# Will this change to a Trainium2 kernel pass its check?

The kernel runs 3 model parts in a row (pe, gru, lumina) on the 8 cores of one Trainium2 chip. It is written with Tile and Bass and kept as a source tree under src/, which a build step joins into one file. The check builds it, runs it in the instruction-level simulator with the race detector on, and compares the outputs with a reference. The source before the change passes.

## The change

~~~diff
--- a/src/common/lanes.py
+++ b/src/common/lanes.py
@@ -1,12 +1,13 @@
 from contextlib import contextmanager
-ENGINES = ("tensor", "vector", "scalar", "gpsimd")
+ENGINES = ("tensor", "vector", "scalar", "gpsimd", "sync")
 class Lanes:
     def __init__(self, kit, name):
         self.kit, self.name = kit, name
-        self.sems = {e: kit.tc.alloc_semaphore(f"{name}_{e}") for e in ENGINES}
+        self.sems = {e: kit.tc.alloc_semaphore(f"{name}_{e}") for e in ENGINES[:4]}
         self.count = dict.fromkeys(ENGINES, 0)
         self.seen = {(a, b): 0 for a in ENGINES for b in ENGINES}
         self.last, self.unmarked = {}, {e: set() for e in ENGINES}
+        self.extra = []
     @contextmanager
     def section(self):
         done = {}
@@ -15,6 +16,8 @@
             for tensor, marks in self.last.items():
                 for engine, n in marks.items():
                     done.setdefault((self.sems[engine], n), []).append(self.kit.arena.placed[tensor][:])
+            for key, tile in self.extra:
+                done.setdefault(key, []).append(tile[:])
             assert not any(self.unmarked.values()), f"unmarked at the end: {self.unmarked}"
     def _waits(self, engine, after):
         need = {}
@@ -52,6 +55,10 @@
     def pool(self, method, *args, after=(), mark=True, **kwargs):
         after = [*after, ("gpsimd", self.count["gpsimd"])]
         return self._emit("gpsimd", method, after, mark, (), args, kwargs)
+    def sp(self, method, *args, after=(), **kwargs):
+        for other, n in self._waits("sync", after):
+            self.kit.nc.sync.wait_ge(self.sems[other], n)
+        return getattr(self.kit.nc.sync, method)(*args, **kwargs)
     def group(self, out, pairs, after=(), **kwargs):
         pairs = list(pairs)
         for i, (lhsT, rhs) in enumerate(pairs):
--- a/src/common/stream.py
+++ b/src/common/stream.py
@@ -16,6 +16,15 @@
         with self.kit.tc.tile_critical(name=f"load{self.n}", done={(sem, 16): [tile[:]] for sem in sems}):
             for sem, (out, src) in zip(sems, pieces):
                 queue.dma_start(out=out, in_=src).then_inc(sem, 16)
+    def load_in(self, L, items, after):
+        n = 0
+        for tile, parts in items:
+            for part in parts:
+                for out, src in _pieces(*part):
+                    sem = self.ring[n]
+                    n += 1
+                    L.sp("dma_start", out=out, in_=src, after=after).then_inc(sem, 16)
+                    L.extra.append(((sem, 16), tile))
 def _pieces(out, src):
     if len(out.shape) < 3:
         return [(out, src)]
--- a/src/lumina/front.py
+++ b/src/lumina/front.py
@@ -3,7 +3,7 @@
 from src.common.warm import warm
 from src.gru import outputs as gru_outputs
 from src.gru.config import SEQ
-from src.lumina import attention, heads
+from src.lumina import attention, heads, load, modulate
 from src.lumina.config import DH, HEADS, KD, KX, OWN, SPLIT, T, TT
 class Front:
     def __init__(self, kit):
@@ -26,10 +26,13 @@
     kit.exchange.gather(lu.nall[:], kit.gru.n[:].rearrange("p k t -> p (k t)"), "R p c -> S p R c", hold=True)
 def run(kit):
     f = Front(kit)
+    gains, late = modulate.gains(f.L), load.late_weights(kit)
     with f.L.section():
         tail = gru_outputs.other_steps(f.L, kit, [f.psum[:, 3], f.psum[:, 4]])
         warm(f.L, f.psum[:, 5], kit.lumina.wqkv[:, 0, 0:512], 6)
+        gains()
         heads.shape_input(f)
+        kit.stream.load_in(f.L, late, [f.ready[0]])
         heads.project(f)
         heads.rotate_and_root(f)
         heads.norm_and_turn(f)
--- a/src/lumina/modulate.py
+++ b/src/lumina/modulate.py
@@ -1,33 +1,44 @@
-from src.common.matmul import accumulate
 from src.common.names import ACTF, ALU, BF, F32, P
 from src.lumina.config import KD, MOD_TILES, MODS
-def silu_of_condition(kit):
-    nc, lu, arena = kit.nc, kit.lumina, kit.arena
-    lu.cols.turn(nc, arena.bank("lu_modbank", [P, 1024], BF), kit.const.ident)
-    cond = lu.cols.cols_of("cond")
-    work = arena.tile("lu_silu", [P, 3, KD], F32)
-    a, b, s = (work[:, i, :] for i in range(3))
-    nc.vector.tensor_scalar_min(a, cond, 0.0)
-    nc.vector.tensor_scalar_max(b, cond, 0.0)
-    nc.scalar.activation(out=a, in_=a, func=ACTF.Exp)
-    nc.scalar.activation(out=b, in_=b, func=ACTF.Exp, scale=-1.0)
-    nc.vector.tensor_tensor(out=b, in0=a, in1=b, op=ALU.add)
-    nc.vector.reciprocal(b, b)
-    nc.vector.tensor_tensor(out=s, in0=a, in1=b, op=ALU.mult)
-    lu.silu = arena.tile("lu_silub", [P, KD], BF)
-    nc.vector.tensor_tensor(out=lu.silu[:], in0=s, in1=cond, op=ALU.mult)
-def modulate(kit):
-    nc, lu, arena = kit.nc, kit.lumina, kit.arena
-    bank = arena.bank("lu_modbank", [P, MOD_TILES], F32)
-    for m in range(MOD_TILES):
-        accumulate(kit, bank[:, m : m + 1], ((lu.wmod[:, k, P * m : P * m + P], lu.silu[:, k : k + 1]) for k in range(KD)))
-    own = arena.tile("lu_modown", [P, MOD_TILES], F32)
-    nc.vector.tensor_tensor(out=own[:], in0=bank[:], in1=lu.cols.cols_of("b_mod"), op=ALU.add)
-    lu.mods = arena.tile("lu_mods", [P, 8, MOD_TILES], F32)
-    kit.exchange.gather(lu.mods[:], own[:], "R p m -> S p R m")
-    lu.more = arena.tile("lu_more", [P, 2, KD], F32)
-    for i, m in enumerate((1, 4)):
-        nc.vector.tensor_scalar_add(lu.more[:, i, :], mod(kit, m), 1.0)
+class Modulation:
+    def __init__(self, kit, L):
+        arena = kit.arena
+        self.kit, self.L, self.m = kit, L, 0
+        self.work = arena.tile("lu_silu", [P, 3, KD], F32)
+        self.silu = arena.tile("lu_silub", [P, KD], BF)
+        self.own = arena.tile("lu_modown", [P, MOD_TILES], F32)
+    def silu_of_condition(self, bank, after):
+        L, cols = self.L, self.kit.lumina.cols
+        turned = L.turn(bank[:, : cols.n], cols.rows[:], after=after, mark=True)
+        read = L.dve("tensor_copy", out=cols.cols[:], in_=bank[:, : cols.n], after=[turned])
+        cond = cols.cols_of("cond")
+        a, b, s = (self.work[:, i, :] for i in range(3))
+        low = L.dve("tensor_scalar_min", a, cond, 0.0, after=[read])
+        high = L.dve("tensor_scalar_max", b, cond, 0.0)
+        low = L.act("activation", out=a, in_=a, func=ACTF.Exp, after=[low])
+        high = L.act("activation", out=b, in_=b, func=ACTF.Exp, scale=-1.0, after=[high])
+        mark = L.dve("tensor_tensor", out=b, in0=a, in1=b, op=ALU.add, after=[low, high])
+        mark = L.dve("reciprocal", b, b, after=[mark])
+        mark = L.dve("tensor_tensor", out=s, in0=a, in1=b, op=ALU.mult, after=[mark])
+        self.ready = L.dve("tensor_tensor", out=self.silu[:], in0=s, in1=cond, op=ALU.mult, after=[mark])
+        return read
+    def piece(self, bank, n, after):
+        w = self.kit.lumina.wmod
+        for m in range(self.m, self.m + n):
+            pairs = [(w[:, k, P * m : P * m + P], self.silu[:, k : k + 1]) for k in range(KD)]
+            self.mark = self.L.group(bank[:, m : m + 1], pairs, after=[self.ready, *after])
+        self.m += n
+    def finish(self, bank):
+        assert self.m == MOD_TILES
+        return self.L.dve("tensor_tensor", out=self.own[:], in0=bank, in1=self.kit.lumina.cols.cols_of("b_mod"), op=ALU.add, after=[self.mark])
+    def gather(self):
+        lu = self.kit.lumina
+        lu.mods = self.kit.arena.tile("lu_mods", [P, 8, MOD_TILES], F32)
+        self.kit.exchange.gather(lu.mods[:], self.own[:], "R p m -> S p R m")
+def gains(L):
+    lu = L.kit.lumina
+    lu.more = L.kit.arena.tile("lu_more", [P, 2, KD], F32)
+    return lambda: [L.dve("tensor_scalar_add", lu.more[:, i, :], mod(L.kit, m), 1.0) for i, m in enumerate((1, 4))]
 def mod(kit, m):
     assert 0 <= m < MODS
     return kit.lumina.mods[:].rearrange("p r i -> p (r i)")[:, KD * m : KD * m + KD]
--- a/src/lumina/plan.py
+++ b/src/lumina/plan.py
@@ -2,7 +2,7 @@
 from src.common.lay import lay, lay_banks
 from src.lumina.config import D, DH, FF, HEADS, KD, KF, KX, MOD_TILES, OWN, QKV, T
 BUFS = [
-    *lay(54 * KB, ("lu_wmod", KD * MOD_TILES * 128 * 2, "setup", "lu_mod")),
+    *lay(54 * KB, ("lu_wmod", KD * MOD_TILES * 128 * 2, "setup", "pe_attn")),
     *lay(
         86 * KB,
         ("lu_wqkv", KD * QKV * 2, "gru_drive", "lu_qkv"),
@@ -19,7 +19,7 @@
         ("lu_yT", KD * OWN * 2, "lu_out", "lu_out"),
         ("lu_mix", 8 * 2 * OWN * 2, "lu_qkv", "lu_swap"),
     ),
-    *lay(22 * KB, ("lu_wgu", KD * 2 * FF * 2, "gru_steps", "lu_ffn")),
+    *lay(22 * KB, ("lu_wgu", KD * 2 * FF * 2, "lu_enter", "lu_ffn")),
     *lay(
         196 * KB,
         ("lu_nall", 8 * KX * OWN * 2, "gru_drive", "lu_qkv"),
@@ -63,7 +63,6 @@
     *lay(189 * KB + 512, ("lu_sums", KD * OWN * 4, "lu_out", "lu_out")),
 ]
 BANKS = [
-    *lay_banks(2, ("lu_modbank", 1, "lu_mod", "lu_mod")),
     *lay_banks(0, ("lu_front", 8, "lu_qkv", "lu_attn")),
     *lay_banks(0, ("lu_back", 4, "lu_oproj", "lu_spread")),
     *lay_banks(0, ("lu_mlp", 5, "lu_ffn", "lu_ffn"), ("lu_mlp2", 3, "lu_ffn", "lu_ffn")),
--- a/src/memory.py
+++ b/src/memory.py
@@ -3,7 +3,7 @@
 from src.lumina import plan as lumina_plan
 from src.pe import plan as pe_plan
 STAGES = (
-    "setup pe_norm pe_qkv pe_attn lu_mod pe_swap pe_oproj pe_up pe_down pe_out gru_drive gru_steps gru_out "
+    "setup pe_norm pe_qkv pe_attn pe_swap pe_oproj pe_up pe_down pe_out gru_drive gru_steps gru_out "
     "lu_enter lu_qkv lu_attn lu_swap lu_oproj lu_spread lu_ffn lu_reduce lu_out"
 ).split()
 CONSTANTS = lay(
@@ -22,13 +22,13 @@
     ("pe_low", 2 * 8, "pe_norm", "pe_attn"),
     ("pe_inv", 2 * 16, "pe_norm", "pe_attn"),
     ("pe_bias", 3 * 4, "pe_norm", "pe_attn"),
-    ("lu_rows", 256, "setup", "lu_mod"),
-    ("lu_cols", 21 * 4, "setup", "lu_mod"),
-    ("lu_silu", 3 * 12 * 4, "setup", "lu_mod"),
-    ("lu_silub", 12 * 2, "setup", "lu_mod"),
-    ("lu_modown", 9 * 4, "lu_mod", "pe_swap"),
+    ("lu_rows", 256, "setup", "pe_attn"),
+    ("lu_cols", 21 * 4, "setup", "pe_attn"),
+    ("lu_silu", 3 * 12 * 4, "setup", "pe_attn"),
+    ("lu_silub", 12 * 2, "setup", "pe_attn"),
+    ("lu_modown", 9 * 4, "setup", "pe_swap"),
     ("lu_mods", 72 * 4, "setup", "lu_out"),
-    ("lu_more", 24 * 4, "lu_mod", "lu_out"),
+    ("lu_more", 24 * 4, "lu_enter", "lu_out"),
     ("lu_root", 2 * 24, "lu_qkv", "lu_qkv"),
     ("lu_trig", 2 * 2 * 32 * 2, "setup", "gru_steps"),
     ("lu_gains", 2 * 64 * 2, "setup", "gru_steps"),
--- a/src/pe/ffn.py
+++ b/src/pe/ffn.py
@@ -1,18 +1,31 @@
 from src.common.names import ACTF, ALU, P
 from src.pe.config import FF, KD, KF
+FIRST = 6
 def up(b):
     L, pe = b.L, b.kit.pe
     b.gelu = []
     part = FF // 4
     scaled = L.dve("tensor_tensor", out=pe.bias_down[:], in0=pe.cols.cols_of("b_down"), in1=pe.cols.cols_of("ls_m"), op=ALU.mult)
-    for m in range(KF):
+    slots = [b.banks.take() for _ in range(FIRST)]
+    for k in range(KD):
+        for m, (slot, bank, free) in enumerate(slots):
+            w, at = pe.wup[P * m // part], P * m % part
+            flags = dict(start=k == 0, stop=k == KD - 1, after=[b.h2_ready[k], *free], mark=k == KD - 1)
+            mark = L.pe("matmul", bank, lhsT=w[:, k, at : at + P], rhs=b.h2[:, k, :], **flags)
+            if k == KD - 1:
+                _gelu(b, m, slot, bank, mark)
+    for m in range(FIRST, KF):
         w, at = pe.wup[P * m // part], P * m % part
         slot, bank, free = b.banks.take()
-        mark = L.group(bank, ((w[:, k, at : at + P], b.h2[:, k, :]) for k in range(KD)), after=[*b.h2_ready, *free])
-        b.gelu.append(L.act("activation", out=b.hid[:, m], in_=bank, func=ACTF.Gelu_apprx_tanh, bias=pe.cols.col("b_up", m), after=[mark]))
-        b.banks.give(slot, b.gelu[-1])
-        if m < KD:
-            b.shifted = L.dve("tensor_scalar", out=pe.x1[:, m], in0=pe.x1[:, m], scalar1=pe.bias_down[:, m : m + 1], scalar2=None, op0=ALU.add, after=[scaled])
+        mark = L.group(bank, ((w[:, k, at : at + P], b.h2[:, k, :]) for k in range(KD)), after=free)
+        _gelu(b, m, slot, bank, mark)
+        if m - FIRST < KD:
+            x1 = pe.x1[:, m - FIRST]
+            b.shifted = L.dve("tensor_scalar", out=x1, in0=x1, scalar1=pe.bias_down[:, m - FIRST : m - FIRST + 1], scalar2=None, op0=ALU.add, after=[scaled])
+def _gelu(b, m, slot, bank, mark):
+    bias = b.kit.pe.cols.col("b_up", m)
+    b.gelu.append(b.L.act("activation", out=b.hid[:, m], in_=bank, func=ACTF.Gelu_apprx_tanh, bias=bias, after=[mark]))
+    b.banks.give(slot, b.gelu[-1])
 def down(b):
     L, pe = b.L, b.kit.pe
     part = KF // 8
--- a/src/pe/finish.py
+++ b/src/pe/finish.py
@@ -17,14 +17,13 @@
         self.free = [self.L.dve("tensor_copy", out=out, in_=self.bank[:HALF, :512], after=[mark])]
 def send(kit):
     pe = kit.pe
-    out = kit.outs[0][:, :].rearrange("(t s j) f -> s t j f", s=8, j=SPAN)
-    for t in range(TILES):
-        half, at = divmod(t * SPAN, HALF)
-        kit.nc.sync.dma_start(out=out[0, t], in_=pe.ytok[at : at + SPAN, half])
     pe.sent = ToRank0(kit, "pe", [2, HALF, D], "a p f -> p a f")
     pe.sent.send(pe.ytok[:])
 def store(kit):
     out = kit.outs[0][:, :].rearrange("(t s j) f -> s t j f", s=8, j=SPAN)
+    for t in range(TILES):
+        half, at = divmod(t * SPAN, HALF)
+        kit.nc.gpsimd.dma_start(out=out[0, t], in_=kit.pe.ytok[at : at + SPAN, half])
     def write(queue, parts):
         rows = parts.rearrange("s a (t j) f -> s (a t) j f", j=SPAN)
         for t in range(TILES):
--- a/src/pe/front.py
+++ b/src/pe/front.py
@@ -1,10 +1,12 @@
 from src.common.lanes import Lanes, Ring
 from src.common.names import BF, F32, P
+from src.lumina.modulate import Modulation
 from src.pe import attention, norm, qkv
 from src.pe.config import CHUNKS, D, HEADS, KD, SPAN, T, TILES
 UNITS = attention.UNITS
 EARLY = 1
 AHEAD = ((4, 3, 3, 3, 3), (3, 3, 3, 2, 2), (3, 3, 3, 2, 2), (2, 2, 1, 1, 1), (1, 1, 1, 1, 1), (0,) * 5)
+MOD_UNITS = (1, 2, 3)
 class Front:
     def __init__(self, kit):
         arena, pe = kit.arena, kit.pe
@@ -29,6 +31,8 @@
         self.smax = Ring([self.psum[:, 6], self.psum[:, 7]])
         self.free = {bank: [] for bank in range(8)}
         self.stats, self.evac = {}, {}
+        self.mod = Modulation(kit, self.L)
+        self.modbank = self.psum[:, 4, 300:309]
         self.projected, self.ready = {}, {}
         self.reduced, self.joined, self.row, self.exp, self.mixed, self.divided = {}, {}, {}, {}, {}, {}
     def bf16(self, bank):
@@ -45,11 +49,13 @@
         qkv.fold_norm(f)
         qkv.fill_rows(f)
         qkv.trig_tables(f)
+        f.free[4] = [f.mod.silu_of_condition(f.bf16(4), f.free[4])]
         todo = _maxima(f)
         _project(f, 0, turn=(2, 3, 4, 5), stats=(4, 5))
         _project(f, 1, turn=(6, 7, 8, 9), stats=(6, 7, 8, 9))
         _project(f, 2, todo=todo)
         _attend(f, todo)
+    return f.mod
 def _project(f, c, turn=(), todo=None, stats=()):
     turn = list(turn)
     for t in stats[::2]:
@@ -103,10 +109,14 @@
                 next(todo)
             if pair == 1 and u > 1 and u % HEADS:
                 attention.store(f, u - 2)
+            if u in MOD_UNITS and pair == 0:
+                f.mod.piece(f.modbank, 3, f.free[4])
             if u and pair >= 1:
                 attention.mix(f, u - 1, pair - 1)
         if u:
             attention.divide(f, u - 1)
+        if u == MOD_UNITS[-1]:
+            f.free[4] = [f.mod.finish(f.modbank)]
     for i in range(attention.unit(last)[4]):
         attention.mix(f, last, i)
     attention.divide(f, last)
--- a/src/pe/outproj.py
+++ b/src/pe/outproj.py
@@ -26,17 +26,11 @@
 def second_norm(b):
     L, pe = b.L, b.kit.pe
     centered, root = b.norm.center(2)
+    rstd = b.norm.rstd(1)
     b.h2_ready = []
-    half = KD // 2
-    gained = [L.dve("tensor_scalar_mul", b.c[:, k], b.c[:, k], pe.cols.col("g_m", k), after=[*centered, b.norm.squared]) for k in range(KD)]
-    for i in range(2):
-        here = slice(half * i, half * i + half)
-        mark = L.dve("tensor_tensor", out=b.c[:, here], in0=b.c[:, here], in1=b.norm.rstd(half), op=ALU.mult, after=[root, *gained])
-        for k in range(half * i, half * i + half):
-            bias = pe.cols.col("b_m", k)
-            if k % 4:
-                done = L.act("activation", out=b.h2[:, k], in_=b.c[:, k], func=ACTF.Identity, bias=bias, after=[mark])
-            else:
-                done = L.dve("tensor_scalar_add", b.h2[:, k], b.c[:, k], bias, after=[mark])
-            b.h2_ready.append(done)
+    for k in range(KD):
+        gain, bias = pe.cols.col("g_m", k), pe.cols.col("b_m", k)
+        c = b.c[:, k]
+        mark = L.dve("scalar_tensor_tensor", out=c, in0=c, scalar=gain, in1=rstd[:, 0], op0=ALU.mult, op1=ALU.mult, after=[root, *centered, b.norm.squared])
+        b.h2_ready.append(L.act("activation", out=b.h2[:, k], in_=c, func=ACTF.Identity, bias=bias, after=[mark]))
 
--- a/src/pe/qkv.py
+++ b/src/pe/qkv.py
@@ -25,7 +25,7 @@
 def join_bias(f):
     L, cols = f.L, f.kit.pe.cols
     bank = f.bf16(4)
-    turned = L.turn(bank[:, : cols.n], cols.rows[:], mark=True)
+    turned = L.turn(bank[:, : cols.n], cols.rows[:], after=f.free[4], mark=True)
     mark = L.dve("tensor_copy", out=cols.cols[:], in_=bank[:, : cols.n], after=[turned])
     for i, name in enumerate(("b_q", "b_k", "b_v")):
         done = L.dve("tensor_tensor", out=f.bias[:, i : i + 1], in0=f.psum[:, 5, i : i + 1], in1=cols.col(name), op=ALU.add, after=[mark, *f.free[5]])
--- a/src/schedule.py
+++ b/src/schedule.py
@@ -7,7 +7,6 @@
 from src.lumina import front as lu_front
 from src.lumina import load as lu_load
 from src.lumina import mlp as lu_mlp
-from src.lumina import modulate as lu_modulate
 from src.lumina import rope as lu_rope
 from src.pe import back as pe_back
 from src.pe import finish as pe_finish
@@ -29,15 +28,15 @@
     lu_load.small_loads(kit)
     kit.stream.load(lu_load.mod_weights(kit))
     kit.stream.load(pe_load.early_weights(kit))
-    pe_front.run(kit)
+    mod = pe_front.run(kit)
     kit.stream.load(pe_load.own_rows(kit, pid))
     kit.stream.load(pe_load.late_weights(kit))
     pe_outproj.swap(kit)
     pe_norm.own_residual(kit)
     gru_load.small_loads(kit)
     gru_drive.first_state(kit)
-    lu_modulate.silu_of_condition(kit)
-    lu_modulate.modulate(kit)
+    mod.gather()
+    kit.tc.no_sync_barrier()
     lu_load.trig_loads(kit)
     lu_rope.tables(kit)
     kit.stream.load(pe_load.up_weights(kit, "pe_wup2", 2))
@@ -47,7 +46,6 @@
     kit.stream.load(lu_load.early_weights(kit), depth=4)
     gru_run.run(kit)
     pe_finish.send(kit)
-    kit.stream.load(lu_load.late_weights(kit), depth=4)
 def lumina_layer(kit):
     lu_front.gather(kit)
     kit.tc.no_sync_barrier()
~~~

## Review

The change moves the modulation into the PE front. This look is to find out: in which order does src/schedule.py issue the phases around this move?

~~~text
$ cat -n src/schedule.py | sed -n '1,80p'
1	from src.gru import drive as gru_drive
2	from src.gru import load as gru_load
3	from src.gru import outputs as gru_outputs
4	from src.gru import run as gru_run
5	from src.lumina import back as lu_back
6	from src.lumina import finish as lu_finish
7	from src.lumina import front as lu_front
8	from src.lumina import load as lu_load
9	from src.lumina import mlp as lu_mlp
10	from src.lumina import modulate as lu_modulate
11	from src.lumina import rope as lu_rope
12	from src.pe import back as pe_back
13	from src.pe import finish as pe_finish
14	from src.pe import front as pe_front
15	from src.pe import load as pe_load
16	from src.pe import norm as pe_norm
17	from src.pe import outproj as pe_outproj
18	from src.pe import qkv as pe_qkv
19	def run(kit):
20	    pe_layer(kit)
21	    gru_layer(kit)
22	    lumina_layer(kit)
23	def pe_layer(kit):
24	    nc, pe = kit.nc, kit.pe
25	    pid = nc.sync.partition_id()
26	    pe_load.first_loads(kit)
27	    kit.stream.load(pe_load.first_weights(kit))
28	    pe_qkv.wide_trig(kit)
29	    lu_load.small_loads(kit)
30	    kit.stream.load(lu_load.mod_weights(kit))
31	    kit.stream.load(pe_load.early_weights(kit))
32	    pe_front.run(kit)
33	    kit.stream.load(pe_load.own_rows(kit, pid))
34	    kit.stream.load(pe_load.late_weights(kit))
35	    pe_outproj.swap(kit)
36	    pe_norm.own_residual(kit)
37	    gru_load.small_loads(kit)
38	    gru_drive.first_state(kit)
39	    lu_modulate.silu_of_condition(kit)
40	    lu_modulate.modulate(kit)
41	    lu_load.trig_loads(kit)
42	    lu_rope.tables(kit)
43	    kit.stream.load(pe_load.up_weights(kit, "pe_wup2", 2))
44	    pe_back.run(kit)
45	def gru_layer(kit):
46	    kit.stream.load(gru_load.weights(kit))
47	    kit.stream.load(lu_load.early_weights(kit), depth=4)
48	    gru_run.run(kit)
49	    pe_finish.send(kit)
50	    kit.stream.load(lu_load.late_weights(kit), depth=4)
51	def lumina_layer(kit):
52	    lu_front.gather(kit)
53	    kit.tc.no_sync_barrier()
54	    pe_finish.store(kit)
55	    lu_front.run(kit)
56	    lu_back.swap(kit)
57	    lu_back.run(kit)
58	    lu_back.gather(kit)
59	    kit.tc.no_sync_barrier()
60	    gru_outputs.send_and_store(kit)
61	    mlp = lu_mlp.Mlp(kit)
62	    mlp.first_half()
63	    mlp.scatter(0)
64	    mlp.second_half()
65	    mlp.scatter(1)
66	    lu_finish.run(kit)
67	    lu_finish.send_and_store(kit)
~~~

The first look showed the phase order: modulation at lines 39 to 40. The change adds a sync engine and an extra list to Lanes. This look is to find out: how do section, _waits and _emit in src/common/lanes.py build the waits and the done map?

~~~text
$ cat -n src/common/lanes.py | sed -n '1,80p'
1	from contextlib import contextmanager
2	ENGINES = ("tensor", "vector", "scalar", "gpsimd")
3	class Lanes:
4	    def __init__(self, kit, name):
5	        self.kit, self.name = kit, name
6	        self.sems = {e: kit.tc.alloc_semaphore(f"{name}_{e}") for e in ENGINES}
7	        self.count = dict.fromkeys(ENGINES, 0)
8	        self.seen = {(a, b): 0 for a in ENGINES for b in ENGINES}
9	        self.last, self.unmarked = {}, {e: set() for e in ENGINES}
10	    @contextmanager
11	    def section(self):
12	        done = {}
13	        with self.kit.tc.tile_critical(name=self.name, done=done):
14	            yield self
15	            for tensor, marks in self.last.items():
16	                for engine, n in marks.items():
17	                    done.setdefault((self.sems[engine], n), []).append(self.kit.arena.placed[tensor][:])
18	            assert not any(self.unmarked.values()), f"unmarked at the end: {self.unmarked}"
19	    def _waits(self, engine, after):
20	        need = {}
21	        for other, n in after:
22	            if n > self.seen[engine, other]:
23	                need[other] = max(n, need.get(other, 0))
24	        for other, n in need.items():
25	            self.seen[engine, other] = n
26	        return list(need.items())
27	    def _emit(self, engine, method, after, mark, operands, args, kwargs):
28	        waits = self._waits(engine, after)
29	        issuer = getattr(self.kit.nc, engine)
30	        attach = 0 if engine == "tensor" else 1
31	        for other, n in waits[attach:]:
32	            issuer.wait_ge(self.sems[other], n)
33	        ins = getattr(issuer, method)(*args, **kwargs)
34	        for other, n in waits[:attach]:
35	            ins.wait_op(self.sems[other], n, "sem-ge")
36	        names = self.unmarked[engine]
37	        names.update(ap.tensor.name for ap in (*args, *kwargs.values(), *operands) if hasattr(ap, "tensor"))
38	        if not mark:
39	            return None
40	        ins.then_inc(self.sems[engine], 1)
41	        self.count[engine] += 1
42	        for name in names:
43	            self.last.setdefault(name, {})[engine] = self.count[engine]
44	        names.clear()
45	        return (engine, self.count[engine])
46	    def pe(self, method, *args, after=(), mark=False, **kwargs):
47	        return self._emit("tensor", method, after, mark, (), args, kwargs)
48	    def dve(self, method, *args, after=(), mark=True, **kwargs):
49	        return self._emit("vector", method, after, mark, (), args, kwargs)
50	    def act(self, method, *args, after=(), mark=True, **kwargs):
51	        return self._emit("scalar", method, after, mark, (), args, kwargs)
52	    def pool(self, method, *args, after=(), mark=True, **kwargs):
53	        after = [*after, ("gpsimd", self.count["gpsimd"])]
54	        return self._emit("gpsimd", method, after, mark, (), args, kwargs)
55	    def group(self, out, pairs, after=(), **kwargs):
56	        pairs = list(pairs)
57	        for i, (lhsT, rhs) in enumerate(pairs):
58	            last = i == len(pairs) - 1
59	            mark = self.pe("matmul", out, lhsT=lhsT, rhs=rhs, start=i == 0, stop=last, after=after if i == 0 else (), mark=last, **kwargs)
60	        return mark
61	    def turn(self, out, in_, after=(), mark=False):
62	        rows, base = in_.shape[0], in_.base_partition()
63	        ident = self.kit.const.ident[base : base + rows, base : base + rows]
64	        return self.pe("transpose", out=out, in_=in_, identity=ident, after=after, mark=mark)
65	class Ring:
66	    def __init__(self, bufs, free=None):
67	        self.bufs = bufs
68	        self.free = free or [[] for _ in bufs]
69	        self.at = -1
70	    def take(self):
71	        self.at = (self.at + 1) % len(self.bufs)
72	        return self.at, self.bufs[self.at], self.free[self.at]
73	    def give(self, at, *marks):
74	        self.free[at] = list(marks)
~~~

Lanes line 17 builds done from last marks. Hazard to open: bank 4 shared with the modulation columns. Question: where does src/pe/front.py use bank 4 and free[4]?

~~~text
$ cat -n src/pe/front.py | sed -n '1,80p'
1	from src.common.lanes import Lanes, Ring
2	from src.common.names import BF, F32, P
3	from src.pe import attention, norm, qkv
4	from src.pe.config import CHUNKS, D, HEADS, KD, SPAN, T, TILES
5	UNITS = attention.UNITS
6	EARLY = 1
7	AHEAD = ((4, 3, 3, 3, 3), (3, 3, 3, 2, 2), (3, 3, 3, 2, 2), (2, 2, 1, 1, 1), (1, 1, 1, 1, 1), (0,) * 5)
8	class Front:
9	    def __init__(self, kit):
10	        arena, pe = kit.arena, kit.pe
11	        self.kit, self.L = kit, Lanes(kit, "front")
12	        self.psum = arena.bank("pe_front", [P, 8, 512], F32)
13	        self.work = arena.tile("pe_stats", [P, TILES, 16], F32)
14	        nrm = arena.tile("pe_nrm", [P, 4, D], BF)
15	        self.nrm = Ring([nrm[:, i] for i in range(4)])
16	        self.hT = arena.tile("pe_hT", [P, KD, T], BF)
17	        self.raw = arena.tile("pe_raw", [P, 2, T], BF)
18	        turned = arena.tile("pe_turned", [P, 2, 2, 512], BF)
19	        self.turned = Ring([turned[:, i] for i in range(2)])
20	        self.bias = arena.tile("pe_bias", [P, 3], F32)
21	        self.cos, self.sin = arena.tile("pe_cos", [P, T], BF), arena.tile("pe_sin", [P, T], BF)
22	        self.pT = arena.tile("pe_pT", [P, 2, TILES, 512], BF)
23	        self.mixn = arena.tile("pe_mixn", [P, 2, 4, P], BF)
24	        self.small = arena.tile("pe_small", [P, 2, 4, 4], F32)
25	        self.low = arena.tile("pe_low", [P, 2, 4], BF)
26	        self.inverse = arena.tile("pe_inv", [P, 2, 4], F32)
27	        pe.mixT = arena.tile("pe_mixT", [P, 8, TILES, SPAN], BF)
28	        self.turn = Ring([self.bf16(0), self.bf16(1)])
29	        self.smax = Ring([self.psum[:, 6], self.psum[:, 7]])
30	        self.free = {bank: [] for bank in range(8)}
31	        self.stats, self.evac = {}, {}
32	        self.projected, self.ready = {}, {}
33	        self.reduced, self.joined, self.row, self.exp, self.mixed, self.divided = {}, {}, {}, {}, {}, {}
34	    def bf16(self, bank):
35	        return self.psum[:, bank].bitcast(BF)
36	def run(kit):
37	    f = Front(kit)
38	    qkv.head_tiles(f)
39	    with f.L.section():
40	        f.L.act("preload_act_table_set", "natural_log_exp_and_others", mark=False)
41	        norm.rows(f, (0, 1))
42	        norm.turn(f, 0)
43	        norm.turn(f, 1)
44	        norm.rows(f, (2, 3))
45	        qkv.fold_norm(f)
46	        qkv.fill_rows(f)
47	        qkv.trig_tables(f)
48	        todo = _maxima(f)
49	        _project(f, 0, turn=(2, 3, 4, 5), stats=(4, 5))
50	        _project(f, 1, turn=(6, 7, 8, 9), stats=(6, 7, 8, 9))
51	        _project(f, 2, todo=todo)
52	        _attend(f, todo)
53	def _project(f, c, turn=(), todo=None, stats=()):
54	    turn = list(turn)
55	    for t in stats[::2]:
56	        norm.rows(f, (t, t + 1))
57	    def between(n=2):
58	        if turn:
59	            norm.turn(f, turn.pop(0))
60	        for _ in range(n if todo else 0):
61	            next(todo)
62	    at, n = CHUNKS[c]
63	    for i in range(2):
64	        qkv.project(f, i, c)
65	        if (i, c) == (0, 0):
66	            qkv.join_bias(f)
67	        qkv.store_raw(f, i, c)
68	        between()
69	    for i in range(2):
70	        qkv.rotate(f, i, c)
71	        for t in range(n // P // 2):
72	            qkv.values(f, c, n // P // 2 * i + t)
73	            between(1 if n == 512 else 2)
74	    qkv.store_values(f, c)
75	    while turn:
76	        norm.turn(f, turn.pop(0))
77	def _maxima(f):
78	    for u in range(EARLY):
79	        for j in range(2):
80	            for i in range(4):
~~~

The looks showed bank 4 in the joined PE tile. Question: which bodies in src/lumina/front.py run before the new load?

~~~text
$ cat -n src/lumina/front.py | sed -n '1,60p'
1	from src.common.lanes import Lanes
2	from src.common.names import BF, F32, P
3	from src.common.warm import warm
4	from src.gru import outputs as gru_outputs
5	from src.gru.config import SEQ
6	from src.lumina import attention, heads
7	from src.lumina.config import DH, HEADS, KD, KX, OWN, SPLIT, T, TT
8	class Front:
9	    def __init__(self, kit):
10	        arena, lu = kit.arena, kit.lumina
11	        self.kit, self.L = kit, Lanes(kit, "lumina")
12	        self.psum = arena.bank("lu_front", [P, 8, 512], F32)
13	        self.hT = arena.tile("lu_hT", [P, KD, T], BF)
14	        shape = [P, TT, 2, HEADS, DH]
15	        self.square, self.unit, self.crossed = (arena.tile(f"lu_{n}", shape, F32) for n in ("square", "unit", "crossed2"))
16	        self.qk = arena.tile("lu_qk", shape, BF)
17	        self.root = arena.tile("lu_root", [P, TT, 2, HEADS], F32)
18	        self.v = arena.tile("lu_v", [P, TT, HEADS * DH], BF)
19	        self.qkT = arena.tile("lu_qkT", [DH, 2, HEADS, T], BF)
20	        self.p, self.pT = (arena.tile(f"lu_{n}", [P, HEADS, TT, T], BF) for n in ("p", "pT"))
21	        self.small = arena.tile("lu_small", [P, HEADS, 2, TT], F32)
22	        lu.mix = arena.tile("lu_mix", [SPLIT, 8, 2, OWN], BF)
23	def gather(kit):
24	    lu = kit.lumina
25	    lu.nall = kit.arena.tile("lu_nall", [P, 8, KX * OWN], BF)
26	    kit.exchange.gather(lu.nall[:], kit.gru.n[:].rearrange("p k t -> p (k t)"), "R p c -> S p R c", hold=True)
27	def run(kit):
28	    f = Front(kit)
29	    with f.L.section():
30	        tail = gru_outputs.other_steps(f.L, kit, [f.psum[:, 3], f.psum[:, 4]])
31	        warm(f.L, f.psum[:, 5], kit.lumina.wqkv[:, 0, 0:512], 6)
32	        heads.shape_input(f)
33	        heads.project(f)
34	        heads.rotate_and_root(f)
35	        heads.norm_and_turn(f)
36	        attention.attend(f, tail)
37	        assert SEQ * 2 == OWN
~~~

The gain is now computed in the section before heads.shape_input. Question: which marks does src/lumina/heads.py wait for before it reads lu.more?

~~~text
$ cat -n src/lumina/heads.py | sed -n '1,75p'
1	from src.common.names import ACTF, ALU, BF, P
2	from src.common.norms import inverse_root
3	from src.gru.config import SEQ
4	from src.lumina.config import DH, EPS, HEADS, KD, KX, T, TT
5	from src.lumina.modulate import mod
6	QK = 2 * HEADS * DH
7	def shape_input(f):
8	    L, lu = f.L, f.kit.lumina
9	    nall = lu.nall[:].rearrange("p r (k i j) -> p k r i j", k=KX, j=SEQ)
10	    gain, shift = lu.more[:, 0, :], mod(f.kit, 0)
11	    f.ready = []
12	    for i in range(KD):
13	        out = f.hT[:, i].rearrange("p (i r j) -> p r i j", r=8, j=SEQ)
14	        g, s = gain[:, i : i + 1], shift[:, i : i + 1]
15	        if i % 3 == 2:
16	            done = L.act("activation", out=out, in_=nall[:, i % KX], func=ACTF.Identity, bias=s, scale=g)
17	        else:
18	            done = L.dve("tensor_scalar", out=out, in0=nall[:, i % KX], scalar1=g, scalar2=s, op0=ALU.mult, op1=ALU.add)
19	        f.ready.append(done)
20	def project(f):
21	    L, w = f.L, f.kit.lumina.wqkv
22	    f.projected = {}
23	    for k in range(KD):
24	        for t in range(TT):
25	            here = f.hT[:, k, P * t : P * t + P]
26	            flags = dict(start=k == 0, stop=k == KD - 1, after=[f.ready[k]], mark=k == KD - 1)
27	            f.projected[t, "qk"] = L.pe("matmul", f.psum[:, t, :QK], lhsT=here, rhs=w[:, k, :QK], **flags)
28	            f.projected[t, "v"] = L.pe("matmul", f.psum[:, (2, 7)[t], : QK // 2], lhsT=here, rhs=w[:, k, QK:], **flags)
29	def _views(f, t):
30	    return f.psum[:, t, :QK].rearrange("p (q h e) -> p q h e", q=2, h=HEADS), f.square[:, t], f.unit[:, t], f.root[:, t], f.crossed[:, t]
31	def squares(f, t, after):
32	    L = f.L
33	    qk, square, _, root, _ = _views(f, t)
34	    for q in range(2):
35	        for h in range(HEADS):
36	            mark = L.act("activation", out=square[:, q, h], in_=qk[:, q, h], func=ACTF.Square, accum_out=root[:, q, h : h + 1], after=[f.projected[t, "qk"], *after])
37	    f.rooted[t] = inverse_root(L, root, root, EPS, 1.0 / DH, [mark])
38	    f.values = L.act("copy", out=f.v[:, t], in_=f.psum[:, (2, 7)[t], : QK // 2], after=[f.projected[t, "v"]])
39	    return mark
40	def rotate(f, t, after):
41	    L, lu = f.L, f.kit.lumina
42	    qk, _, unit, _, crossed = _views(f, t)
43	    ready = [f.projected[t, "qk"], *after]
44	    table = lu.straight[:, t].rearrange("p q i two -> p q (i two)")[:, :, None, :].to_broadcast([P, 2, HEADS, DH])
45	    straight = L.dve("tensor_tensor", out=unit, in0=qk, in1=table, op=ALU.mult, after=ready)
46	    pairs = qk.rearrange("p q h (i two) -> p q h i two", two=2)
47	    out = crossed.rearrange("p q h (i two) -> p q h i two", two=2)
48	    for two in range(2):
49	        table = lu.crossed[:, t, :, None, :, two].to_broadcast([P, 2, HEADS, DH // 2])
50	        mark = L.dve("tensor_tensor", out=out[:, :, :, :, two], in0=pairs[:, :, :, :, 1 - two], in1=table, op=ALU.mult, after=ready)
51	    f.rotated[t] = L.dve("tensor_tensor", out=unit, in0=unit, in1=crossed, op=ALU.add, after=[straight, mark])
52	    return mark
53	def rotate_and_root(f):
54	    f.rotated, f.rooted = {}, {}
55	    first = squares(f, 0, [])
56	    second = rotate(f, 1, [])
57	    rotate(f, 0, [first])
58	    squares(f, 1, [second])
59	def norm_and_turn(f):
60	    L = f.L
61	    shape = [P, 2, HEADS, DH]
62	    for t in range(TT):
63	        _, _, unit, root, _ = _views(f, t)
64	        after = [f.rotated[t], f.rooted[t]]
65	        done = L.dve("tensor_tensor", out=f.qk[:, t], in0=unit, in1=root[:, :, :, None].to_broadcast(shape), op=ALU.mult, after=after)
66	        bank = f.psum[:DH, 5 + t].bitcast(BF)[:, : 2 * HEADS * P].rearrange("e (q h t) -> e q h t", q=2, h=HEADS)
67	        for q in range(2):
68	            for h in range(HEADS):
69	                mark = L.turn(bank[:, q, h, :], f.qk[:, t, q, h, :], after=[done], mark=(q, h) == (1, HEADS - 1))
70	        f.turned = L.act("copy", out=f.qkT[:, :, :, P * t : P * t + P], in_=bank, after=[mark])
71	    assert T == TT * P
~~~

The lines showed shape_input of src/lumina/heads.py reading lu.more on vector and scalar without an after, while the change writes lu.more by vector in the same section: a hazard. The hazard in bank 4 needs its other users. Question: which columns of bank 4 does src/pe/attention.py use in the units where the modulation pieces are written?

~~~text
$ cat -n src/pe/attention.py | sed -n '1,80p'
1	from src.common.names import ACTF, ALU, AX, P
2	from src.pe.config import CHUNKS, HEADS, SCALE, SPAN, TILES
3	UNITS = [(c, h) for c in (1, 2, 0) for h in range(HEADS)]
4	def unit(u):
5	    c, h = UNITS[u]
6	    at, n = CHUNKS[c]
7	    return c, h, at, n, n // P
8	def scores_max(f, u, i, j):
9	    L, pe = f.L, f.kit.pe
10	    c, h, at, n, tiles = unit(u)
11	    key, width = CHUNKS[j]
12	    slot, bank, free = f.smax.take()
13	    q = pe.q[h][:, at + P * i : at + P * i + P]
14	    mark = L.pe("matmul", bank[:, :width], lhsT=q, rhs=pe.k[h][:, key : key + width], start=True, stop=True, after=[f.ready[0, c], f.ready[1, j], f.filled, *free], mark=True)
15	    f.reduced[u] = L.dve("tensor_reduce", out=f.small[:, u % 2, i, j : j + 1], in_=bank[:, :width], axis=AX.X, op=ALU.max, after=[mark])
16	    f.smax.give(slot, f.reduced[u])
17	def join_max(f, u):
18	    tiles = unit(u)[4]
19	    out, parts = f.low[:, u % 2, :tiles], f.small[:, u % 2, :tiles, 0:3]
20	    f.joined[u] = f.L.dve("tensor_reduce", out=out, in_=parts, axis=AX.X, op=ALU.max, negate=True, after=[f.reduced[u]])
21	def place_max(f, u):
22	    L = f.L
23	    c, h, at, n, tiles = unit(u)
24	    row = f.bf16(5)
25	    for i in range(tiles):
26	        turned = L.turn(row[64:65, P * i : P * i + P], f.low[:, u % 2, i : i + 1], after=[f.joined[u], *f.free[5]], mark=i == tiles - 1)
27	    f.row[u] = L.act("copy", out=f.kit.pe.q[h][64:65, at : at + n], in_=row[64:65, :n], after=[turned])
28	    f.free[5] = [f.row[u]]
29	def scores(f, u, pair):
30	    L, pe = f.L, f.kit.pe
31	    c, h, at, n, tiles = unit(u)
32	    slot, bank, free = f.scores.take()
33	    for i in range(2):
34	        key = P * (2 * pair + i)
35	        mark = L.pe("matmul", bank[:, i, :n], lhsT=pe.k[h][:, key : key + P], rhs=pe.q[h][:, at : at + n], start=True, stop=True, after=[f.row[u], *free], mark=i == 1)
36	    out = f.pT[:, u % 2, 2 * pair : 2 * pair + 2, :n]
37	    f.exp[u] = L.act("activation", out=out, in_=bank[:, :, :n], func=ACTF.Exp, scale=SCALE, after=[mark, *f.mixed.get(u - 2, [])])
38	    f.scores.give(slot, f.exp[u])
39	def mix(f, u, i):
40	    c, h, at, n, tiles = unit(u)
41	    done = f.mixed.setdefault(u, [])
42	    if i >= tiles or len(done) > i:
43	        return
44	    pairs = [(f.pT[:, u % 2, t, P * i : P * i + P], f.kit.pe.v65[:, t, h, :]) for t in range(TILES)]
45	    done.append(f.L.group(f.psum[:, 4, 65 * i : 65 * i + 65], pairs, after=[f.exp[u], f.ready[2, 2], *f.free[4]]))
46	def divide(f, u):
47	    L = f.L
48	    c, h, at, n, tiles = unit(u)
49	    bank = f.psum[:, 4, : 65 * tiles].rearrange("p (t e) -> p t e", e=65)
50	    inverse = f.inverse[:, u % 2, :tiles]
51	    mark = L.dve("reciprocal", inverse, bank[:, :, 64], after=f.mixed[u])
52	    shape = [P, tiles, 64]
53	    out = f.mixn[:, c % 2, :tiles, 64 * h : 64 * h + 64]
54	    f.divided[u] = L.dve("tensor_tensor", out=out, in0=bank[:, :, 0:64], in1=inverse[:, :, None].to_broadcast(shape), op=ALU.mult, after=[mark])
55	    f.free[4] = [f.divided[u]]
56	def store(f, u):
57	    L = f.L
58	    c, h, at, n, tiles = unit(u)
59	    first = at // P
60	    bank = f.bf16(5)
61	    for i in range(tiles):
62	        mark = L.turn(bank[:, P * i : P * i + P], f.mixn[:, c % 2, i, :], after=[f.divided[u - 1], f.divided[u], *f.free[5]], mark=i == tiles - 1)
63	    src = bank[:, :n].rearrange("p (t s j) -> p s t j", s=8, j=SPAN)
64	    out = f.kit.pe.mixT[:, :, first : first + tiles, :]
65	    f.free[5] = [L.act("activation", out=out, in_=src, func=ACTF.Identity, bias=f.bias[:, 2:3], after=[mark])]
~~~

The hazard in bank 4 begins in the projection. Question: how does join_bias in src/pe/qkv.py use free[4]?

~~~text
$ cat -n src/pe/qkv.py | sed -n '1,80p'
1	from src.common.names import ACTF, ALU, BF, P
2	from src.pe.config import CHUNKS, HEADS, KD, T, TILES
3	def head_tiles(f):
4	    L, pe, arena = f.L, f.kit.pe, f.kit.arena
5	    pe.q = [arena.tile("pe_q", [P, T], BF, h, HEADS) for h in range(HEADS)]
6	    pe.k = [arena.tile("pe_k", [P, T], BF, h, HEADS) for h in range(HEADS)]
7	    pe.v65 = arena.tile("pe_v65", [P, TILES, HEADS, 65], BF)
8	def fill_rows(f):
9	    L, pe = f.L, f.kit.pe
10	    for tile in (*pe.k, *pe.q):
11	        L.pool("memset", tile[64:P, :], 0.0)
12	    for tile in pe.k:
13	        L.pool("memset", tile[64:65, :], 1.0)
14	    f.filled = L.pool("memset", pe.v65[:, :, :, 64:65], 1.0)
15	def fold_norm(f):
16	    L, pe = f.L, f.kit.pe
17	    bank = f.psum[:, 5]
18	    f.weights = []
19	    for i, w in enumerate(pe.wqkv):
20	        mark = L.group(bank[:, i : i + 1], [(w[:, k, :], pe.first[:, 1, k : k + 1]) for k in range(KD)])
21	        gain = pe.first[:, 0, :, None].to_broadcast([P, KD, P])
22	        op = L.pool if i else L.dve
23	        f.weights.append(op("tensor_tensor", out=w[:], in0=w[:], in1=gain, op=ALU.mult, after=[mark]))
24	    f.free[5] = [mark]
25	def join_bias(f):
26	    L, cols = f.L, f.kit.pe.cols
27	    bank = f.bf16(4)
28	    turned = L.turn(bank[:, : cols.n], cols.rows[:], mark=True)
29	    mark = L.dve("tensor_copy", out=cols.cols[:], in_=bank[:, : cols.n], after=[turned])
30	    for i, name in enumerate(("b_q", "b_k", "b_v")):
31	        done = L.dve("tensor_tensor", out=f.bias[:, i : i + 1], in0=f.psum[:, 5, i : i + 1], in1=cols.col(name), op=ALU.add, after=[mark, *f.free[5]])
32	    f.free[4], f.free[5] = [mark], [done]
33	    f.biased = done
34	def wide_trig(kit):
35	    pe = kit.pe
36	    pe.wide = kit.arena.tile("pe_trig128", [P, 2, TILES, HEADS, 32, 2], BF)
37	    for i in range(2):
38	        for h in range(HEADS):
39	            for two in range(2):
40	                kit.nc.gpsimd.tensor_copy(out=pe.wide[:, i, :, h, :, two], in_=pe.trig[:, i])
41	def trig_tables(f):
42	    L, wide = f.L, f.kit.pe.wide
43	    for i, table in enumerate((f.cos, f.sin)):
44	        banks = f.psum[:, (6, 2)[i] : (6, 2)[i] + 2].rearrange("p b n -> p (b n)").bitcast(BF)
45	        for t in range(TILES):
46	            mark = L.turn(banks[:, P * t : P * t + P], wide[:, i, t].rearrange("p h i two -> p (h i two)"), mark=t == TILES - 1)
47	        src = banks[:, :T].rearrange("f (t p) -> f p t", p=P)
48	        f.trig = L.act("copy", out=table[:].rearrange("f (p t) -> f p t", t=TILES), in_=src, after=[mark])
49	        for bank in range(2):
50	            f.free[(6, 2)[i] + bank] = [f.trig]
51	    f.smax.free = [f.free[6], f.free[7]]
52	def project(f, i, c):
53	    at, n = CHUNKS[c]
54	    bank = f.psum[:, 2 + i]
55	    tiles = [f.evac[t] for t in range(at // P, (at + n) // P)]
56	    pairs = [(f.kit.pe.wqkv[i][:, k, :], f.hT[:, k, at : at + n]) for k in range(KD)]
57	    f.projected[i] = f.L.group(bank[:, :n], pairs, after=[*tiles, f.weights[i], *f.free[2 + i]])
58	def store_raw(f, i, c):
59	    at, n = CHUNKS[c]
60	    out, bias = f.raw[:, i, at : at + n], f.bias[:, i : i + 1]
61	    done = f.L.act("activation", out=out, in_=f.psum[:, 2 + i, :n], func=ACTF.Identity, bias=bias, after=[f.projected[i], f.biased])
62	    f.free[2 + i] = [done]
63	def rotate(f, i, c):
64	    L, pe = f.L, f.kit.pe
65	    at, n = CHUNKS[c]
66	    cols = slice(at, at + n)
67	    (raw,) = f.free[2 + i]
68	    slot, work, free = f.turned.take()
69	    straight, crossed = work[:, 0], work[:, 1]
70	    bank = f.psum[:, 4]
71	    mark = L.pe("matmul", bank[:, :n], lhsT=f.kit.const.turn[:], rhs=f.raw[:, i, cols], start=True, stop=True, after=[raw, *f.free[4]], mark=True)
72	    a = L.pool("tensor_tensor", out=straight[:, :n], in0=f.raw[:, i, cols], in1=f.cos[:, cols], op=ALU.mult, after=[raw, f.trig, *free])
73	    b = L.dve("tensor_tensor", out=crossed[:, :n], in0=bank[:, :n], in1=f.sin[:, cols], op=ALU.mult, after=[mark, f.trig, *free])
74	    f.free[4] = [b]
75	    for h, out in enumerate((pe.q, pe.k)[i]):
76	        rows = slice(64 * h, 64 * h + 64)
77	        done = L.dve("tensor_tensor", out=out[0:64, cols], in0=straight[rows, :n], in1=crossed[rows, :n], op=ALU.add, after=[a, b])
78	    f.turned.give(slot, done)
79	    f.ready[i, c] = done
80	def values(f, c, i):
~~~

The lu.more hazard also needs the page on critical sections. Question: where in docs are tile_critical and the ordering inside it described?

~~~text
$ grep -rnE 'tile_critical|same engine|no_sync_barrier|race detect' docs
(library or docs, not printed)
~~~

The docs grep pointed to docs/trainium-docs/programming-models/02-tile.md, and its line 118 rules out automatic waits between the instructions of such a section. The order before shape_input depends on the tail. Question: what does other_steps in src/gru/outputs.py emit at once?

~~~text
$ cat -n src/gru/outputs.py | sed -n '1,80p'
1	from src.common.names import ALU, BF, ENG, F32, P
2	from src.common.norms import ColumnNorm
3	from src.common.rank0 import ToRank0
4	from src.gru.config import D, KD, LAST, ROWS, SEQ, STEPS
5	from src.gru.drive import tokens
6	from src.lumina.config import EPS
7	FIRST = ROWS - LAST
8	def _project(L, gru, bank, rows, after):
9	    n = rows.stop - rows.start
10	    out = bank[:, : KD * n].rearrange("p (m t) -> p m t", t=n)
11	    for m in range(KD):
12	        pairs = [(gru.wo[:, k, P * m : P * m + P], gru.trail[:, k].rearrange("p i j -> p (i j)")[:, rows]) for k in range(KD)]
13	        mark = L.group(out[:, m], pairs, after=after)
14	    return out, mark
15	def last_steps(g):
16	    L, gru = g.L, g.kit.gru
17	    at, bank, free = g.products.take()
18	    out, mark = _project(L, gru, bank, slice(FIRST, ROWS), [g.ready, *free])
19	    g.done = L.dve("tensor_tensor", out=gru.yT[:, :, FIRST:], in0=out, in1=g.shifted[:], op=ALU.add, after=[mark, g.based])
20	def norm(g):
21	    L, arena, gru = g.L, g.kit.arena, g.kit.gru
22	    L.act("preload_act_table_set", "natural_log_exp_and_others", mark=False)
23	    shape = [P, KD, LAST]
24	    c, sq, gru.n = arena.tile("lu_c0", shape, F32), arena.tile("lu_sq0", shape, BF), arena.tile("lu_n0", shape, BF)
25	    stat = arena.tile("lu_stat0", [P, 2, LAST], F32)
26	    x = gru.yT[:, :, FIRST:]
27	    column = ColumnNorm(L, x, x, c[:], sq[:], g.psum[:, 7, : 2 * LAST].rearrange("p (i t) -> p i t", i=2), stat[:], EPS)
28	    for i in range(KD):
29	        column.add(i, [g.done])
30	    centered, root = column.center(1)
31	    L.dve("tensor_tensor", out=gru.n[:], in0=c[:], in1=column.rstd(KD), op=ALU.mult, after=[*centered, root])
32	def other_steps(L, kit, banks):
33	    gru = kit.gru
34	    gru.ytok = kit.arena.tile("gru_ytok", [ROWS, D], BF)
35	    out, mark = _project(L, gru, banks[0], slice(0, FIRST), [])
36	    for k in range(KD):
37	        x = tokens(kit, k)[:, :FIRST]
38	        mark = L.dve("scalar_tensor_tensor", out=gru.yT[:, k, :FIRST], in0=out[:, k], scalar=gru.cols.col("b_o", k), in1=x, op0=ALU.add, op1=ALU.add, after=[mark])
39	    rows = banks[1].bitcast(BF)
40	    for k in range(KD):
41	        turned = L.turn(rows[:ROWS, P * k : P * k + P], gru.yT[:, k, :], after=[mark], mark=k == KD - 1)
42	    return L.act("copy", out=gru.ytok[:], in_=rows[:ROWS, :D], after=[turned])
43	def send_and_store(kit):
44	    gru = kit.gru
45	    out = kit.outs[1][:, :].rearrange("(t s j) f -> s t j f", s=8, j=SEQ)
46	    for t in range(STEPS):
47	        kit.nc.sync.dma_start(out=out[0, t], in_=gru.ytok[SEQ * t : SEQ * t + SEQ, :])
48	    def write(queue, parts):
49	        for t in range(STEPS):
50	            queue.dma_start(out=out[1:8, t].rearrange("s j f -> j s f"), in_=parts[:, SEQ * t : SEQ * t + SEQ].rearrange("s j f -> j s f"))
51	    to = ToRank0(kit, "gru", [ROWS, D], "p f -> p f")
52	    to.send(gru.ytok[:])
53	    to.store(ENG.Pool, write)
~~~

The up projection now takes six banks at once. Question: how many banks does the ring in src/pe/back.py hold?

~~~text
$ cat -n src/pe/back.py | sed -n '1,50p'
1	from src.common.lanes import Lanes, Ring
2	from src.common.names import BF, F32, P
3	from src.common.norms import ColumnNorm
4	from src.pe import ffn, outproj
5	from src.pe.config import EPS, KD, KF, OWN
6	class Back:
7	    def __init__(self, kit):
8	        arena, pe = kit.arena, kit.pe
9	        self.kit, self.L = kit, Lanes(kit, "back")
10	        psum = arena.bank("pe_back", [P, 7, 512], F32)
11	        self.banks = Ring([psum[:, i, :OWN] for i in range(6)])
12	        shape = [P, KD, OWN]
13	        pe.x1 = arena.tile("pe_x1", shape, F32)
14	        self.h2 = arena.tile("pe_h2", shape, BF)
15	        work, n = arena.tile("pe_work", [P, KF * OWN], BF), KD * OWN
16	        self.x1b, self.sq = (work[:, n * i : n * i + n].rearrange("p (k t) -> p k t", k=KD) for i in range(2))
17	        self.c = work[:, 2 * n : 4 * n].bitcast(F32).rearrange("p (k t) -> p k t", k=KD)
18	        self.hid = work[:].rearrange("p (k t) -> p k t", k=KF)
19	        self.stat = arena.tile("pe_stat2", [P, 2, OWN], F32)
20	        sums = psum[:, 6, : 2 * OWN].rearrange("p (i t) -> p i t", i=2)
21	        self.norm = ColumnNorm(self.L, pe.x1[:], self.x1b, self.c, self.sq, sums, self.stat[:], EPS)
22	        pe.bias_o, pe.bias_down = (arena.tile(f"pe_bias_{i}", [P, KD], F32) for i in ("o", "down"))
23	        pe.yT = arena.tile("pe_yT", shape, BF)
24	def run(kit):
25	    b = Back(kit)
26	    with b.L.section():
27	        outproj.residual_with_bias(b)
28	        outproj.project(b)
29	        outproj.second_norm(b)
30	        b.L.act("preload_act_table_set", "gelu_apprx_tanh_and_others", mark=False)
31	        ffn.up(b)
32	        ffn.down(b)
~~~

The bank 4 writers and readers that were read all go through free[4]. Question: does warm in src/common/warm.py make scalar wait for anything before shape_input?

~~~text
$ cat -n src/common/warm.py | sed -n '1,20p'
1	def warm(L, bank, moving, n):
2	    width = moving.shape[-1]
3	    for i in range(n):
4	        L.pe("matmul", bank[:, :width], lhsT=L.kit.const.ones[: moving.shape[0], :], rhs=moving, start=True, stop=True, mark=i == n - 1)
~~~

The answer is no: src/common/warm.py line 4 emits matmuls through L.pe and nothing on scalar. The page on Tile rules out automatic waits between the instructions of a section. The write of lu.more by vector and its read by scalar therefore stay unordered.

## Verdict

1. The change writes lu.more in the Lumina section through L.dve (gains), directly before heads.shape_input. Before, modulate wrote it in ordinary code and Tile ordered the section after it.
2. Deciding risk: heads.py line 16 reads gain on scalar for i = 2 with no after, and line 18 reads it on vector with no after. The marks of gains are discarded. lanes.py lines 21 to 36 wait for listed marks, and Tile adds none between instructions of a section. The last scalar instruction before, outputs.py line 42, waits for turns that follow vector marks older than gains. warm uses L.pe. Nothing orders vector's write before scalar's read: the hazard fires.
3. Bank 4: qkv.py lines 71 and 74, attention.py lines 45 and 55, the pieces and finish hand over through free[4]. Columns 300 to 308 lie past 4*65 = 260. Closed.
4. PE up: hid shares bytes with c (back.py lines 17 and 18), but the first gelu follows matmuls that waited for all the h2 marks. Closed.

Forecast: data race.

## The check

~~~text
tile_stack_pe_gru_lumina.py: 45 modules, 1797 lines
E   concourse.bass_interp.WorkerRaceCondition: Worker process crashed during simulation: 1 (exit code 1), 2 (exit code 1), 3 (exit code 1), 4 (exit code 1), 5 (exit code 1), 6 (exit code 1), 7 (exit code 1), 8 (exit code 1)
E   Worker 1 raised bass_rust.RaceCondition: Single-core race (core 0)
E   READ(lu_more_4791) without proper synchronization with prior op WRITE(lu_more_4791) which is DVE instruction #267, but this READ is only synchronized with DVE instructions through #265.
E   Prior Instruction I-4852 : DVE TensorScalarPtr wait:S[DMAHOSTGEN3_88]>=16 out=[dt.float32@lu_more_4791_set:[[24, 128], [1, 12]]] in=[dt.float32@lu_mods_1571_set+12:[[72, 128], [1, 12]], 1] op0=AluOpType.add reverse0=False op1=AluOpType.bypass reverse1=False apply_transpose=False is_tensor_scalar_addr=False is_scalar_tensor_tensor=False is_tensor_tensor_scan=False negate_second_output=False  update:S[lumina_vector]++1 layer=timed_kernel
E   Current Instruction I-4854 : DVE TensorScalarPtr wait:S[DMAHOSTGEN3_88]>=32 out=[dt.bfloat16@lu_hT_4779_set:[[3072, 128], [16, 8], [128, 2], [1, 16]]] in=[dt.bfloat16@lu_nall_4121_set:[[1536, 128], [192, 8], [1, 32]], dt.float32@lu_more_4791_set:[[24, 128], [1, 1]], dt.float32@lu_mods_1571_set:[[72, 128], [1, 1]]] op0=AluOpType.mult reverse0=False op1=AluOpType.add reverse1=False apply_transpose=False is_tensor_scalar_addr=False is_scalar_tensor_tensor=False is_tensor_tensor_scan=False negate_second_output=False  update:S[lumina_vector]++1 layer=timed_kernel
E   Prior WRITE AP: PhysicalAccessPattern(ap=[[24, 128], [1, 12]], offset=0, dtype=dt.float32, dynamic_ap_info=None, memref='lu_more_4791', memsetref='lu_more_4791_set', shape_register=None, bass_ap=None)
E   Current READ AP: PhysicalAccessPattern(ap=[[24, 128], [1, 1]], offset=0, dtype=dt.float32, dynamic_ap_info=None, memref='lu_more_4791', memsetref='lu_more_4791_set', shape_register=None, bass_ap=None)
E   Shadow view of prior WRITE:1844
E   Shadow view of current READ:1888
E   Prior Instruction Traceback:
E     File "test_sim_stack_pe_gru_lumina.py", line 1161, in test_tile_stack_pe_gru_lumina
E       _rtest()
E     File "test_sim_stack_pe_gru_lumina.py", line 867, in test_tile_stack_pe_gru_lumina
E       _ret = tile_stack_pe_gru_lumina_kernel(tc, ins, outs)
E     File "src/main.py:20, in tile_stack_pe_gru_lumina_kernel
E       schedule__run(kit)
E     File "src/schedule.py:21, in schedule__run
E       schedule__lumina_layer(kit)
E     File "src/schedule.py:53, in schedule__lumina_layer
E       lumina_front__run(kit)
E     File "src/lumina/front.py:33, in lumina_front__run
E       gains()
E     File "src/lumina/modulate.py:41, in <lambda>
E       return lambda: [L.dve("tensor_scalar_add", lu.more[:, i, :], lumina_modulate__mod(L.kit, m), 1.0) for i, m in enumerate((1, 4))]
E     File "src/common/lanes.py:52, in dve
E       return self._emit("vector", method, after, mark, (), args, kwargs)
E     File "src/common/lanes.py:36, in _emit
E       ins = getattr(issuer, method)(*args, **kwargs)
E   Current Instruction Traceback:
E     File "test_sim_stack_pe_gru_lumina.py", line 1161, in test_tile_stack_pe_gru_lumina
E       _rtest()
E     File "test_sim_stack_pe_gru_lumina.py", line 867, in test_tile_stack_pe_gru_lumina
E       _ret = tile_stack_pe_gru_lumina_kernel(tc, ins, outs)
E     File "src/main.py:20, in tile_stack_pe_gru_lumina_kernel
E       schedule__run(kit)
E     File "src/schedule.py:21, in schedule__run
E       schedule__lumina_layer(kit)
E     File "src/schedule.py:53, in schedule__lumina_layer
E       lumina_front__run(kit)
E     File "src/lumina/front.py:34, in lumina_front__run
...
E     File "src/common/lanes.py:36, in _emit
E       ins = getattr(issuer, method)(*args, **kwargs)
E   caused by RuntimeError: in instruction I-4854: OpDebugInfo(OpDebugInfoData { op_name: None, tensorizer_id: None, filename: Some("tile_stack_pe_gru_lumina.py"), lineno: Some(456), bass_funcname: Some("common_lanes__Lanes._emit"), kernel_name: Some("test_tile_stack_pe_gru_lumina:timed_kernel"), 
E   (The other workers' errors are in this exception's `raised`, and on stderr.)
1 failed
~~~

## Finding the cause

The check reports this pair first: vector instruction I-4854 reads lu_more unsynchronized with the vector write I-4852. The lines of src/lumina/heads.py read earlier show the read. Question: does the check pass once the first mark of gains reaches every reader in shape_input?

The race detector names the read of lu_more by vector instruction I-4854 (shape_input, src/lumina/heads.py line 18, i = 0) against the write by vector instruction I-4852 (gains, src/lumina/modulate.py line 41). That write is vector instruction 267, and the read is synchronized with vector instructions through 265. The change moved the write of lu.more from ordinary code, where Tile ordered it, into the Lumina section through L.dve; front.py calls gains() and drops the marks it returns. shape_input passes no after, so Lanes._emit adds no wait on lumina_vector, and Tile adds none between instructions of a section. Being on one engine does not order the pair for the detector. The scalar read at heads.py line 16 lacks the wait as well.

~~~diff
--- a/src/lumina/front.py
+++ b/src/lumina/front.py
@@ -30,8 +30,8 @@
     with f.L.section():
         tail = gru_outputs.other_steps(f.L, kit, [f.psum[:, 3], f.psum[:, 4]])
         warm(f.L, f.psum[:, 5], kit.lumina.wqkv[:, 0, 0:512], 6)
-        gains()
-        heads.shape_input(f)
+        gained = gains()
+        heads.shape_input(f, gained[:1])
         kit.stream.load_in(f.L, late, [f.ready[0]])
         heads.project(f)
         heads.rotate_and_root(f)
--- a/src/lumina/heads.py
+++ b/src/lumina/heads.py
@@ -4,7 +4,7 @@
 from src.lumina.config import DH, EPS, HEADS, KD, KX, T, TT
 from src.lumina.modulate import mod
 QK = 2 * HEADS * DH
-def shape_input(f):
+def shape_input(f, after):
     L, lu = f.L, f.kit.lumina
     nall = lu.nall[:].rearrange("p r (k i j) -> p k r i j", k=KX, j=SEQ)
     gain, shift = lu.more[:, 0, :], mod(f.kit, 0)
@@ -13,9 +13,9 @@
         out = f.hT[:, i].rearrange("p (i r j) -> p r i j", r=8, j=SEQ)
         g, s = gain[:, i : i + 1], shift[:, i : i + 1]
         if i % 3 == 2:
-            done = L.act("activation", out=out, in_=nall[:, i % KX], func=ACTF.Identity, bias=s, scale=g)
+            done = L.act("activation", out=out, in_=nall[:, i % KX], func=ACTF.Identity, bias=s, scale=g, after=after)
         else:
-            done = L.dve("tensor_scalar", out=out, in0=nall[:, i % KX], scalar1=g, scalar2=s, op0=ALU.mult, op1=ALU.add)
+            done = L.dve("tensor_scalar", out=out, in0=nall[:, i % KX], scalar1=g, scalar2=s, op0=ALU.mult, op1=ALU.add, after=after)
         f.ready.append(done)
 def project(f):
     L, w = f.L, f.kit.lumina.wqkv
~~~

The race on lu_more should be gone, since vector and scalar each wait once for the first gain's mark. The second gain is read in a later section, which the done map covers. The kernel likely passes; a further race hidden behind this one remains possible.

~~~text
tile_stack_pe_gru_lumina.py: 45 modules, 1797 lines
Relative error of output 0 in the simulator: 2.964e-03
Relative error of output 1 in the simulator: 3.948e-03
Relative error of output 2 in the simulator: 4.400e-03
1 passed
~~~

The fix was run again with one part left out at a time (lines of the changed kernel):
- src/lumina/front.py:33: needed; without it: E   TypeError: lumina_heads__shape_input() missing 1 required positional argument: 'after'
- src/lumina/heads.py:7: needed; without it: E   TypeError: lumina_heads__shape_input() takes 1 positional argument but 2 were given
- src/lumina/heads.py:16: needed; without it: E   concourse.bass_interp.WorkerRaceCondition: Worker process crashed during simulation: 1 (exit code 1), 2 (exit code 1), 3 (exit code 1), 4 (exit code 1), 5 (exit code 1), 6 (exit code 1), 7 (exit c
- src/lumina/heads.py:18: needed; without it: E   concourse.bass_interp.WorkerRaceCondition: Worker process crashed during simulation: 1 (exit code 1), 2 (exit code 1), 3 (exit code 1), 4 (exit code 1), 5 (exit code 1), 6 (exit code 1), 7 (exit c

## Why

The change moved the write of lu_more from ordinary code in src/lumina/modulate.py into the Lumina section, as L.dve instructions issued by gains() in src/lumina/front.py, and dropped the marks they return. In src/lumina/heads.py, shape_input named no mark, so Lanes._emit added no wait on lumina_vector. The detector reported a RaceCondition: vector's read I-4854 followed vector's write I-4852, instruction 267, but was synchronized with vector only through 265. With the first gain's mark passed to both readers, the check passed; leaving out either the scalar or the vector after brought a WorkerRaceCondition back, so each was needed in that patch. The readers of lu_more in shape_input held without a mark while its write stood in ordinary code before the section, failed with the write inside it, and held there once both named its mark.

Read before the verdict: src/schedule.py:1-80, src/common/lanes.py:1-80, src/pe/front.py:1-80, src/lumina/front.py:1-60, src/lumina/heads.py:1-75, src/pe/attention.py:1-80, src/pe/qkv.py:1-80, src/gru/outputs.py:1-80, src/pe/back.py:1-50, src/common/warm.py:1-20.
